# Will this change to a Trainium2 kernel pass its check?

The kernel runs 3 model parts in a row (retnet, hunyuan, clip) on the 8 cores of one Trainium2 chip. It is written with Tile and Bass and kept as a source tree under src/, which a build step joins into one file. The check builds it, runs it in the instruction-level simulator with the race detector on, and compares the outputs with a reference. The source before the change passes.

## The change

~~~diff
--- a/src/common/memory.py
+++ b/src/common/memory.py
@@ -93,8 +93,8 @@
         "sum_ps": "7",
     },
     "hunyuan": {
-        "cond": "5", "mod": "602", "heads": "7", "tp": "012", "qk": "34", "vv": "56", "tq": "7", "first_max": "012350123501",
-        "s": "017", "st": "24", "pv": "6", "memT": "01", "kv": "45", "kT": "6", "vectors": "6",
+        "cond": "5", "mod": "603", "heads": "7", "tp": "012", "qk": "34", "vv": "56", "tq": "7", "first_max": "013501351701",
+        "s": "017", "st": "24", "pv": "6", "memT": "62", "kT": "6", "vectors": "6",
         "own": "12", "mixT": "3", "acc": "012", "cq": "01", "css": "2", "cs": "34730147", "ctp": "5", "cpv": "6", "m2T": "2",
         "co": "017", "mean": "3", "gate": "56", "var": "4", "bup": "7", "up": "012345", "x2": "67", "dn": "012345",
     },
--- a/src/hunyuan/cross.py
+++ b/src/hunyuan/cross.py
@@ -7,25 +7,28 @@
 from src.hunyuan.qkv import rms_of
 @scoped
 def text_turn(L, g):
-    nc = L.nc
+    L.memp[g] = tp = L.bank("memT", [128, 4, 256], BF)
+    for kk in range(4):
+        turn(L.nc, tp[:, kk, :].rearrange("p (i c) -> p i c", i=2), [L.memx[:, i, 4 * g + kk::8] for i in range(2)], L.ident)
+def text_copy(L, g):
     if g == 0:
         L.memT = L.tile("memT", [128, 8, M_TXT], BF)
-    tp = L.bank("memT", [128, 4, 256], BF)
-    for kk in range(4):
-        turn(nc, tp[:, kk, :].rearrange("p (i c) -> p i c", i=2), [L.memx[:, i, 4 * g + kk::8] for i in range(2)], L.ident)
-    (nc.vector.tensor_copy if g else nc.scalar.copy)(L.memT[:, 4 * g:4 * g + 4, :], tp[:])
+    L.nc.scalar.copy(L.memT[:, 4 * g:4 * g + 4, :], L.memp[g][:])
 @scoped
-def text_kv(L, i):
+def text_kv(L, i, half):
     nc = L.nc
-    kv = L.bank("kv", [128, 2, SL])
-    for kt in range(8):
+    if half == 0:
+        L.kv = L.bank("s", [128, 2, SL])
+    for kt in range(4 * half, 4 * half + 4):
         lhs = L.memT[:, kt, 128 * i:128 * i + 128]
-        accumulate(nc, [(kv[:, j, :], lhs, w[:, kt, :], j == 0 and kt == 0, kt == 7) for j, w in enumerate(L.wckv)])
-    z = L.scratch("z", [128, 4, E])
-    bias = L.bckv[:].rearrange("p (a e) -> p a e", e=E)
-    nc.vector.tensor_tensor(z[:], kv[:].rearrange("p a (h e) -> p (a h) e", e=E), bias, ALU.add)
-    nc.vector.tensor_copy(L.vc[:, i, :, 0:E], z[:, 2:4, :])
-    L.kz[i] = z
+        accumulate(nc, [(L.kv[:, j, :], lhs, w[:, kt, :], j == 0 and kt == 0, kt == 7) for j, w in enumerate(L.wckv)])
+    if half:
+        L.kz[i] = L.scratch("z", [128, 4, E])
+        nc.scalar.copy(L.kz[i][:], L.kv[:].rearrange("p a (h e) -> p (a h) e", e=E))
+def text_bias(L, i):
+    z, bias = L.kz[i], L.bckv[:].rearrange("p (a e) -> p a e", e=E)
+    L.nc.vector.tensor_tensor(L.vc[:, i, :, 0:E], z[:, 2:4, :], bias[:, 2:4, :], ALU.add)
+    L.nc.vector.tensor_tensor(z[:, 0:2, :], z[:, 0:2, :], bias[:, 0:2, :], ALU.add)
 @scoped
 def text_norm(L, i):
     k, kn = L.kz[i][:, 0:2, :], L.scratch("zn", [128, 4, E], BF)[:, 0:2, :]
--- a/src/hunyuan/layer.py
+++ b/src/hunyuan/layer.py
@@ -7,13 +7,13 @@
 from src.hunyuan.config import D, E, H, HALF, HT, KT, M_TXT, NT, OWN, RUN, SL
 from src.hunyuan.cross import (
     add_b_co, alloc_cross, co_part, cq_group, cq_norm, cross_scores, cross_turn, cross_values, text_gain, text_kv,
-    text_norm, text_share, text_turn, turn_mix2,
+    text_bias, text_copy, text_norm, text_share, text_turn, turn_mix2,
 )
 from src.hunyuan.ffn import (
     COLUMNS, HALVES, alloc_ffn, centre, deviation, down_columns, down_finish, down_matmul, gate_rows, hand_rows, own_gate,
     move_gate, parts_sent, prepare_up, residual_rows, send_part, split_gate, up_first, up_second,
 )
-from src.hunyuan.loads import load_attention, load_co, load_cross, load_down, load_ffn
+from src.hunyuan.loads import load_attention, load_co, load_down, load_ffn
 from src.hunyuan.mod import finish_mod, part_mod2, share_mod2, share_mod345
 from src.hunyuan.oproj import o_group, residual_base, turn_mix
 from src.hunyuan.plan import ORDER_ATTENTION, ORDER_CROSS, ORDER_HEADS, ORDER_OUTPUT
@@ -26,8 +26,8 @@
     "m": qk_norm, "k": qk_turn, "h": turn_head_vectors,
     "own": lambda L: own_tokens(L), "part": lambda L, _: part_mod2(L), "mod": lambda L, i=345: share_mod2(L) if i == 2 else share_mod345(L), "e": first_max,
     "E": exp_scores, "V": weigh_values, "M": score_max, "R": max_row, "X": share_mix,
-    "w": lambda L, bank, n: L.warm_pe(bank, n), "memT": text_turn,
-    "kv": text_kv, "kn": text_norm, "vec": turn_vectors, "f": finish_mod, "base": residual_base, "mix": turn_mix,
+    "w": lambda L, bank, n: L.warm_pe(bank, n), "memT": text_turn, "memC": text_copy,
+    "kv": text_kv, "kz": text_bias, "kn": text_norm, "vec": turn_vectors, "f": finish_mod, "base": residual_base, "mix": turn_mix,
     "gain": text_gain, "share": text_share,
     "o": lambda L, i: o_group(L, 4 * i),
     "cq": cq_group, "bco": add_b_co, "cn": cq_norm, "cs": cross_scores, "cT": cross_turn, "cv": cross_values,
@@ -64,7 +64,6 @@
     with nc.named_scope("self_attention"):
         run_words(L, ORDER_ATTENTION, STEPS)
 def output(L):
-    load_cross(L)
     L.nc.scalar.preload_act_table_set("natural_log_exp_and_others")
     L.xpT = L.tile("xpT", [128, KT, OWN])
     L.x1T = L.tile("x1T", [128, KT, OWN])
--- a/src/hunyuan/loads.py
+++ b/src/hunyuan/loads.py
@@ -66,11 +66,9 @@
 def load_attention(L):
     L.wo = square(L, "w_o", *3 * (L.areas["w_o_a"],), *3 * (L.areas["w_o_b"],), inner=KT)
     L.wcq = square(L, "w_cq", *6 * (L.areas["w_cq"],))
+    L.wm345, mod = plan_wmod(L, "mod345_", 33 * 128, 33 * 128, L.areas["w_mod345"], pieces=3)
     o, cq = L.wo.loads("w_o"), L.wcq.loads("w_cq")
-    L.stream.later(o[:3] + cq[:3] + o[3:] + cq[3:])
-def load_cross(L):
-    L.wm345, mod = plan_wmod(L, "mod345_", 33 * 128, 33 * 128, L.areas["w_mod345"], pieces=3)
-    L.stream.later(mod, seen=L.mixg[1])
+    L.stream.later(o[:3] + cq[:3] + o[3:] + cq[3:] + mod)
 def load_co(L):
     L.wco = square(L, "w_co", *3 * (L.areas["w_co_a"],), *3 * (L.areas["w_co_b"],))
     L.stream.later(L.wco.loads("w_co"), seen=L.Vall)
--- a/src/hunyuan/plan.py
+++ b/src/hunyuan/plan.py
@@ -1,14 +1,14 @@
 ORDER_HEADS = """
 t01 D s2 a2 q0 Y4 s3 z0 n0 a3 q1 Y5 stores t23 z1 n1 h q2 k0 s4 part2 mod2 z2 n2 a4 q3 t4 k1 s5 z3 a5 q4 k2 n3 open z4 t5 n4
-q5 z5 k3 v5 n5 b5 own e000 e001 k4 m5 e002 e100 k5 e101 e010 e011 e012 memT0
+q5 z5 k3 v5 n5 b5 own e000 e001 k4 m5 e002 e100 memT0 memT1 k5 memC0 e101 e010 e011 e012 memC1
 """
 ORDER_ATTENTION = """
-R0 e102 e110 E00 e111 e112 E01 M200 R1 E02 M201 M202 E10 M210 M211 V00 E11 M212 E12 V01 V02 R2 M300 M301 E20 M302 V10 M310
-E21 M311 V11 M312 E22 V12 X0 R3 memT1 V20 E30 V21 E31 V22 E32 V30 V31 V32 X1
+R0 e102 e110 E00 e111 e112 E01 M200 kv00 R1 E02 M201 M202 E10 M210 M211 kv01 V00 E11 M212 E12 V01 V02 R2 M300 M301 E20 M302
+V10 M310 E21 M311 V11 M312 kv10 E22 V12 X0 R3 kz0 kn0 V20 E30 kv11 V21 E31 V22 E32 kz1 kn1 V30 V31 V32 X1
 """
-ORDER_OUTPUT = "kv0 kn0 kv1 kn1 vec f21 base mix0 gain share wco mix1 o0 o1 o2"
+ORDER_OUTPUT = "gain share vec f21 base w73 mod w73 mix0 wco w72 mix1 o0 o1 o2"
 ORDER_CROSS = """
-cq0 bco cq1 cn0 cq2 cn1 cs0 cq3 cn2 cs1 cT0 load cs2 mod cv0 cn3 cT1 cs3 w32 cv1 cT2 w22 mT0 cv2 cT3
+cq0 bco cq1 cn0 cq2 cn1 cs0 cq3 cn2 cs1 cT0 load cs2 w22 cv0 cn3 cT1 cs3 w32 cv1 cT2 w22 mT0 cv2 cT3
 co0 cv3 mT1 co1 mT2 f33 sg w41 co2
 """
 
--- a/src/hunyuan/qkv.py
+++ b/src/hunyuan/qkv.py
@@ -100,5 +100,5 @@
     nc.gpsimd.memset(L.V[:, :, :, E:E + 1], 1.0)
 def alloc_qkv_phase(L):
     L.hT = L.tile("hT", [128, KT, T], BF)
-    L.st, L.xn, L.acc, L.vv, L.z, L.rms, L.qn, L.kn, L.kz = ({} for _ in range(9))
+    L.st, L.xn, L.acc, L.vv, L.z, L.rms, L.qn, L.kn, L.kz, L.memp = ({} for _ in range(10))
 
--- a/src/retnet/layer.py
+++ b/src/retnet/layer.py
@@ -17,7 +17,7 @@
     "g": g_proj, "rope": rope, "V": evac_v, "G": evac_g, "s": scores, "fade": fade_scores, "pv": values,
     "ln": norm_stats, "gate": norm_gate, "M": chain(turn_mix, share_mix), "T": turn_mix, "m": share_mix,
     "o": out_proj, "r": residual, "O": chain(out_proj, residual), "X": send_x1,
-    "U": chain(second_rms, up_proj, gelu), "t": turn_hid, "D": down_proj, "Y": chain(add_parts, hand_rows),
+    "N": second_rms, "U": chain(up_proj, gelu), "t": turn_hid, "D": down_proj, "Y": chain(add_parts, hand_rows),
 }
 def start(program, ins, out):
     L = Layer(program, ins, out)
--- a/src/retnet/plan.py
+++ b/src/retnet/plan.py
@@ -13,6 +13,6 @@
 qk5 gate4 M4 rope5 O0 v5 V5 X0 O1 s5 fade5 g5 G5 X1
 """
 ORDER_LAST_MIX = "pv5 ln5 o2 gate5 r2 T5"
-FFN_FIRST, FFN_SECOND, FFN_THIRD = "O3 X2 U0 X3", "O4 t0 U1 X4 O5", "t1 U2 D1 t2 Y0 U3 D2 t3 Y1"
-FFN_LAST = ("U4", "D3 t4 Y2"), ("U5", "D4 t5 Y3")
+FFN_FIRST, FFN_SECOND, FFN_THIRD = "O3 X2 N0 U0 X3", ("O4 t0 N1 U1", "X4 O5"), "t1 N2 U2 D1 t2 N3 Y0 U3 D2 t3 N4 Y1"
+FFN_LAST = ("U4", "D3 t4 N5 Y2"), ("U5", "D4 t5 Y3")
 
--- a/src/schedule.py
+++ b/src/schedule.py
@@ -34,8 +34,10 @@
     retnet.open_ffn(r, [h.m01], ["m01"])
     retnet.feed_forward(r, FFN_FIRST)
     hunyuan_loads.prefetch_qkv(h, [r.x1r[b] for b in (2, 3, 3)])
-    retnet.feed_forward(r, FFN_SECOND)
-    silu_cond(h)
+    for i, order in enumerate(FFN_SECOND):
+        retnet.feed_forward(r, order)
+        if i == 0:
+            silu_cond(h)
     retnet.open_rows(r, *hunyuan.early_exchanges(h))
     h.rows_block = r.rows_block
     alloc_heads(h)
~~~

## Review

The diff gives memT banks 6 and 2, drops the kv entry, and makes text_kv take its accumulator from the entry s. Which bank lists do s, st, pv, mod, first_max and memT hold in src/common/memory.py, and which memory area stands there for w_mod345?

~~~text
$ cat -n src/common/memory.py | sed -n '1,80p'
1	END = 212832
2	AREAS = {"fixed": (0, 512)}
3	def place(layer, on, **sizes):
4	    at = AREAS[on][0] if isinstance(on, str) else on
5	    for name, size in sizes.items():
6	        AREAS[name if "." in name else f"{layer}.{name}"] = at, size
7	        at += size
8	place("retnet", 512, keep=20960)
9	place("retnet", 21504, w_o=16384, w_up=16384, landing=49152, small=2112, sends=5728, xts=24672, proj=56320, cycle=8192, attn=12288)
10	place("retnet", "retnet.landing", own_rows=1344, ga8=704, xown=22528, xr=16384, cs=3072, gap=3072, zero=1024, squares=1024)
11	place("retnet", "retnet.landing", part=24576, rows=24576)
12	place("retnet", "retnet.xts", xT=12288, xall=12384)
13	place("retnet", "retnet.xts", w_down=12288)
14	place("retnet", "retnet.proj", **{"hunyuan.w_mod01": 11264}, x1=4096)
15	place("retnet", 160512, recv=24576, tail=24704)
16	place("retnet", "retnet.sends", y=3072)
17	place("hunyuan", "retnet.keep", w_o_a=16896, own=4096)
18	place("hunyuan", "retnet.w_o", heads=8288, w_ck=2976, memx=4096, m2=512, hT=16896)
19	place("hunyuan", "retnet.w_o", gathered=16896, part=5632)
20	place("hunyuan", "hunyuan.part", w_o_b=14080, spare=1792)
21	place("hunyuan", "hunyuan.w_mod01", xn=11264)
22	place("hunyuan", "retnet.rows", x=24576)
23	place("hunyuan", "retnet.xall", w_qkv=11616)
24	place("hunyuan", "retnet.small", work=24640, middle=16896, text=13824, kept_a=32800, kept_b=18464, vectors=2784)
25	place("hunyuan", "hunyuan.work", lead=8288, pt=13824, mix=2112)
26	place("hunyuan", "retnet.w_down", w_mod2=8288)
27	place("hunyuan", "hunyuan.work", cross=24640)
28	place("hunyuan", "hunyuan.work", t4=2816, gap_t4=4352, xb=10688, u3=4608)
29	place("hunyuan", "hunyuan.text", gap_xn=2240, memT=4096, w_cv=3392, early=1920, m01=1024)
30	place("hunyuan", "hunyuan.text", second1=5184, second2=5888, gap_tok=640, x2tok=2112)
31	place("hunyuan", "retnet.landing", w_cq=30976, w_co_a=16896)
32	place("hunyuan", "hunyuan.middle", w_co_b=14080)
33	place("hunyuan", "hunyuan.w_o_a", w_up=16896)
34	place("hunyuan", "hunyuan.middle", w_mod345=16896)
35	place("hunyuan", "hunyuan.w_cq", w_down=16896, gate=5632, hid=9216, recv=16896)
36	place("hunyuan", "hunyuan.gate", part_b=5632)
37	place("hunyuan", 8192, part_c=5632, gsl2=704)
38	place("clip", "hunyuan.own", tokens_a=2816, **{"hunyuan.o_a": 1280})
39	place("clip", "hunyuan.recv", xn=5120)
40	place("clip", "hunyuan.w_up", late=15744, **{"hunyuan.o_b": 1152})
41	place("clip", "hunyuan.gathered", h0=6400, hid=6400, x=3200)
42	place("clip", "hunyuan.part", hm=6400, mix=2048, own=5120, temp=512)
43	place("clip", "hunyuan.spare", cols=1792)
44	place("clip", "hunyuan.w_down", w_up=25600, w_down=25600, gap_t4=768, smask=10240, probs=11008, other=7680)
45	place("clip", 135168, w_o_first=7680, pt=4096, recv=9600)
46	place("clip", "clip.recv", xn_a=2560)
47	place("clip", "clip.w_o_first", y=7680)
48	place("clip", "clip.tokens_a", ln=2816)
49	place("clip", "hunyuan.kept_a", w_qkv=20480, masks=2560, rows=960, tokens_bc=7680, yall=15360, ha=6400)
50	place("clip", "clip.tokens_bc", w_o=7680)
51	STAGES = {
52	    "retnet start": """
53	        fixed r.keep r.w_o r.w_up r.own_rows r.ga8 r.xown r.xr r.cs r.gap r.zero r.squares r.xT r.xall r.proj r.cycle r.attn""",
54	    "retnet attention": "fixed r.keep r.w_o r.w_up r.landing r.small r.sends r.w_down r.xall r.proj r.cycle r.attn",
55	    "retnet ffn": """
56	        fixed r.keep r.w_o r.w_up r.landing r.small r.sends r.w_down r.x1 r.recv r.tail
57	        h.w_mod01 h.w_qkv h.w_cv h.early h.m01 h.vectors""",
58	    "retnet rows": """
59	        fixed r.keep r.part r.rows r.small r.y r.w_down r.x1 r.recv r.tail
60	        h.m01 h.xn h.w_qkv h.heads h.w_ck h.memx h.m2 h.w_cv h.hT h.early h.vectors""",
61	    "hunyuan heads": """
62	        fixed h.hT h.own h.heads h.w_ck h.memx h.m2 h.m01 h.xn h.x h.w_qkv h.memT h.early h.w_mod2 h.w_cv h.kept_a h.kept_b h.vectors""",
63	    "hunyuan attention": """
64	        fixed h.w_o_a h.own h.heads h.w_ck h.memx h.m2 h.m01 h.w_o_b h.pt h.mix h.w_co_b h.memT h.w_cv h.kept_a h.kept_b h.vectors""",
65	    "hunyuan cross": "fixed h.w_o_a h.w_o_b h.w_cq h.w_co_a h.w_co_b h.cross h.second1 h.second2 h.x2tok h.kept_a h.kept_b h.vectors h.gathered",
66	    "hunyuan up": """
67	        fixed h.w_up h.gathered h.part h.w_down h.gate h.hid h.recv h.t4 h.xb h.u3 h.second2 h.x2tok h.kept_b h.vectors
68	        h.o_a c.xn_a
69	        c.tokens_a c.w_qkv c.masks c.rows c.tokens_bc c.cols c.other c.w_o_first""",
70	    "hunyuan down": """
71	        fixed h.part_c h.gsl2 h.o_a h.o_b h.part h.w_down h.part_b h.hid h.recv h.t4 h.x2tok h.kept_b h.vectors
72	        c.h0 c.hid c.x c.mix c.own c.temp c.smask c.probs c.pt c.xn_a
73	        c.tokens_a c.w_qkv c.masks c.rows c.tokens_bc c.cols c.other c.w_o_first""",
74	    "clip start": """
75	        fixed h.o_a h.o_b c.xn c.tokens_a c.h0 c.hid c.x c.hm c.mix c.own c.cols c.other c.w_o_first c.w_qkv c.masks c.rows
76	        c.tokens_bc c.yall c.ha""",
77	    "clip": """
78	        fixed h.o_a h.o_b c.late c.ln c.h0 c.hid c.x c.hm c.mix c.own c.cols c.w_up c.w_down c.other c.smask c.pt c.probs
79	        c.y c.recv c.temp c.w_qkv c.masks c.rows c.w_o c.yall c.ha""",
80	}
~~~

The listing stopped at line 80, so the bank table was not shown. It did show w_mod345 at hunyuan.middle (16896 bytes, line 34), where w_co_b also lies (line 32); w_mod345 is absent from the attention stage on lines 63 and 64. Where are bank entries memT, s, st, vv, tq, first_max and mod, and how is a bank string read?

~~~text
$ cat -n src/common/memory.py | sed -n '80,150p'
80	}
81	def check(stage, names):
82	    full = {"r": "retnet", "h": "hunyuan", "c": "clip"}
83	    spans = [(*AREAS[".".join(full.get(part, part) for part in name.split("."))], name) for name in names.split()]
84	    spans.sort()
85	    for (at, size, name), (start, _, other) in zip(spans, [*spans[1:], (END, 0, "the end")]):
86	        assert at % 32 == 0 and at + size <= start, (stage, name, other)
87	for item in STAGES.items():
88	    check(*item)
89	BANKS = {
90	    "retnet": {
91	        "v_ps": "076000", "g_ps": "543226", "qk_ps": "212613", "st_ps": "27175724", "mix_ps": "045341", "mixT_ps": "534660",
92	        "o_ps": "175767", "x1_ps": "532323", "u_ps": "454545", "hidT_ps": "111113", "d_ps": "0270" + 4 * "0267" + "6734",
93	        "sum_ps": "7",
94	    },
95	    "hunyuan": {
96	        "cond": "5", "mod": "602", "heads": "7", "tp": "012", "qk": "34", "vv": "56", "tq": "7", "first_max": "012350123501",
97	        "s": "017", "st": "24", "pv": "6", "memT": "01", "kv": "45", "kT": "6", "vectors": "6",
98	        "own": "12", "mixT": "3", "acc": "012", "cq": "01", "css": "2", "cs": "34730147", "ctp": "5", "cpv": "6", "m2T": "2",
99	        "co": "017", "mean": "3", "gate": "56", "var": "4", "bup": "7", "up": "012345", "x2": "67", "dn": "012345",
100	    },
101	    "clip": {"t": "120", "mm": "345", "s": "67"},
102	}
~~~

Lines 96 and 97 hold the old strings: mod 602, first_max 012350123501, s 017, st 24, memT 01, kv 45; how a string is stepped was not shown. Starting from L.bank and L.stream.later in the diff: where are bank, later, scratch and warm_pe defined, who calls them in src, and in which files?

~~~text
$ grep -rnE 'def (bank|later|scratch|warm_pe|scoped|tile|loads|plan_wmod|square|preload|mark|seen|turn|accumulate|run_words)\b|bank\("(s|st|mod|memT|kT|vectors|pv|qk|vv|tq|first_max|heads|cq|own|acc|mixT)"|wm345|\.later\(|scratch\("(z|zn)"|mixg' src
src/retnet/config.py:35:    **{f"rope{i}": ("proj", 1) for i in range(4)}, "pT": ("cycle", 2), "mixg": ("cycle", 2), "sg": ("cycle", 3),
src/retnet/config.py:40:TILES = "qk_ps v_ps g_ps qk V sg st_ps pT mix_ps ln mixg mixT mr o_ps x1 x1b x1s x1r rs2 u_ps hid hidT part recv rows"
src/retnet/startup.py:42:    def turn(self, key, pieces, move, room=None):
src/retnet/attn.py:35:    L.mixg[b] = mix = L.scratch("mixg", [P, DV], BF)
src/retnet/attn.py:45:    L.mixT[b] = turn_rows(L, L.mixg[b], "mixT")
src/retnet/loads.py:56:    L.stream.later(L.wo.loads("w_o") + L.wup.loads("w_up") + L.wdn.loads("w_down"), behind=L.sent_xt)
src/hunyuan/cross.py:13:    tp = L.bank("memT", [128, 4, 256], BF)
src/hunyuan/cross.py:24:    z = L.scratch("z", [128, 4, E])
src/hunyuan/cross.py:31:    k, kn = L.kz[i][:, 0:2, :], L.scratch("zn", [128, 4, E], BF)[:, 0:2, :]
src/hunyuan/cross.py:37:    tq = L.bank("kT", [128, 2, 2, 128], BF)
src/hunyuan/cross.py:57:    acc = L.bank("cq", [128, 4, OWN])
src/hunyuan/config.py:29:    "Kall": "kept_a", "Vall": "kept_a", "mixg": "kept_a", "kc": "kept_a", "vc": "kept_a", "x1T": "kept_a",
src/hunyuan/config.py:47:    def warm_pe(self, bank, n):
src/hunyuan/layer.py:43:    L.mixg = [L.tile(f"mixg{hf}", [HALF, 8, SL], BF) for hf in range(2)]
src/hunyuan/layer.py:45:    landing = [L.m345, L.Kall, L.Vall, *L.mixg, L.own]
src/hunyuan/attn.py:23:    row = L.bank("s", [128, 384])
src/hunyuan/attn.py:34:    st = L.bank("st", [128, 2, 512])
src/hunyuan/attn.py:42:        u["pv"] = L.bank("pv", [128, 3, E + 1])
src/hunyuan/attn.py:47:    L.block.broadcast(L.mixg[hf][:], L.units[2 * hf]["mix"][:], f"mix{hf}",
src/hunyuan/vectors.py:15:    ps = L.bank("heads", [128, 1, 32], BF)
src/hunyuan/vectors.py:25:    ps = L.bank("vectors", [128, 1, 96], BF)
src/hunyuan/mod.py:25:    ps = L.bank("mod", [128, len(pieces) * n, 2])
src/hunyuan/mod.py:65:    mod_matvec(L, L.wm345, COLS, part[:])
src/hunyuan/loads.py:22:def plan_wmod(L, key, c0, n, area, pieces=1):
src/hunyuan/loads.py:42:        L.stream.later(w.loads("w_qkv"), seen=arrived)
src/hunyuan/loads.py:48:    L.stream.later([Load("text", moves), *late_vectors(L, "vectors")], seen=arrived)
src/hunyuan/loads.py:63:    L.stream.later(plan, seen=seen)
src/hunyuan/loads.py:64:def square(L, name, *areas, inner=1):
src/hunyuan/loads.py:70:    L.stream.later(o[:3] + cq[:3] + o[3:] + cq[3:])
src/hunyuan/loads.py:72:    L.wm345, mod = plan_wmod(L, "mod345_", 33 * 128, 33 * 128, L.areas["w_mod345"], pieces=3)
src/hunyuan/loads.py:73:    L.stream.later(mod, seen=L.mixg[1])
src/hunyuan/loads.py:76:    L.stream.later(L.wco.loads("w_co"), seen=L.Vall)
src/hunyuan/loads.py:80:    L.stream.later(L.wup.loads("w_up") + L.wdn.loads("w_down")[:2])
src/hunyuan/loads.py:82:    L.stream.later(L.wdn.loads("w_down")[2:], seen=L.cAll[0])
src/hunyuan/qkv.py:41:    qk = L.acc[tt] = L.bank("qk", [128, 2, SL])
src/hunyuan/qkv.py:42:    vv = None if tt == LAST else L.bank("vv", [128, SL])
src/hunyuan/qkv.py:51:    L.vv[tt] = L.bank("vv", [128, SL])
src/hunyuan/qkv.py:55:    z = L.z[tt] = L.scratch("z", [128, 4, E])
src/hunyuan/qkv.py:69:    L.qn[tt] = L.scratch("zn", [128, 4, E], BF)[:]
src/hunyuan/qkv.py:74:    tq = L.bank("tq", [128, 4, 128], BF)
(60 lines in all)
~~~

The 40 lines shown of 60 name src/hunyuan/attn.py lines 23, 34, 42 and 47 as users of s, st, pv and mixg; bank and later themselves were not shown. The text accumulator now takes bank s. Who writes and reads s and st, how many banks does each step take, and which engine reads them?

~~~text
$ cat -n src/hunyuan/attn.py | sed -n '1,70p'
1	from src.common.matmul import product
2	from src.common.names import ACT, ALU, BF
3	from src.common.order import scoped
4	from src.common.softmax import negated_max, quotient
5	from src.hunyuan.config import E, NT, RUN, SL, T
6	def alloc_attention(L):
7	    L.units = [{"id": (hf, h), "neg": L.scratch("neg", [128, 3, 2])} for hf in range(2) for h in range(2)]
8	def alloc_mix(L):
9	    for hf in range(2):
10	        L.units[2 * hf]["mix"] = L.units[2 * hf + 1]["mix"] = L.scratch("mix", [128, 3, SL], BF)
11	def score_max(L, n, part, i, bank="s"):
12	    nc, u = L.nc, L.units[n]
13	    (hf, h), keys = u["id"], slice(part * T // 2, (part + 1) * T // 2)
14	    s = L.bank(bank, [128, 512])[:, 0:T // 2]
15	    product(nc, s, [(L.qT[:, h, 128 * (3 * hf + i):128 * (3 * hf + i) + 128], L.kT[:, h, keys])])
16	    negated_max(nc, u["neg"][:, i, part:part + 1], s)
17	@scoped
18	def first_max(L, n, part, i):
19	    score_max(L, n, part, i, "first_max")
20	def max_row(L, n):
21	    nc, u = L.nc, L.units[n]
22	    hf, h = u["id"]
23	    row = L.bank("s", [128, 384])
24	    neg = L.scratch("negb", [128, 3], BF)
25	    nc.vector.tensor_tensor(neg[:], u["neg"][:, :, 0], u["neg"][:, :, 1], ALU.min)
26	    for i in range(3):
27	        product(nc, row[96:97, 128 * i:128 * i + 128], [(neg[:, i:i + 1], L.ident[:])])
28	    nc.scalar.copy(L.qT[96:97, h, 384 * hf:384 * hf + 384], row[96:97, :])
29	def exp_scores(L, n, k):
30	    nc, u = L.nc, L.units[n]
31	    hf, h = u["id"]
32	    if k == 0:
33	        u["pt"] = L.scratch("pt", [128, NT, 384], BF)
34	    st = L.bank("st", [128, 2, 512])
35	    for j in range(2):
36	        product(nc, st[:, j, 0:384], [(L.kT[:, h, 128 * (2 * k + j):128 * (2 * k + j) + 128], L.qT[:, h, 384 * hf:384 * hf + 384])])
37	    nc.scalar.activation(u["pt"][:, 2 * k:2 * k + 2, :], st[:, :, 0:384], ACT.Exp)
38	def weigh_values(L, n, i):
39	    nc, u = L.nc, L.units[n]
40	    h = u["id"][1]
41	    if i == 0:
42	        u["pv"] = L.bank("pv", [128, 3, E + 1])
43	    product(nc, u["pv"][:, i, :], [(u["pt"][:, k, 128 * i:128 * i + 128], L.V[:, k, h, :]) for k in range(NT)])
44	    if i == 2:
45	        quotient(nc, u["mix"][:, :, E * h:E * h + E], u["pv"], L.scratch("rec", [128, 3])[:], E)
46	def share_mix(L, hf):
47	    L.block.broadcast(L.mixg[hf][:], L.units[2 * hf]["mix"][:], f"mix{hf}",
48	                      rearrange="R (S j) t f -> S (t j) R f", sizes={"j": RUN, "t": 3})
~~~

The previous grep did not show where bank and later are defined. The diff calls L.bank, L.scratch and L.stream.later, so their definitions decide slot reuse and load order. In which files of src do def bank, def scratch, def later, def tile, def scoped and the arena class lie?

~~~text
$ grep -rnE 'def (bank|later|scratch|warm_pe|scoped|tile|loads|run_words|issue|free|release|drop|run)\b|^class |tile_release|\.release\(|BANKS|AREAS' src
src/retnet/config.py:41:class Layer(Stages):
src/retnet/startup.py:9:class Start:
src/hunyuan/config.py:43:class Layer(Stages):
src/hunyuan/config.py:47:    def warm_pe(self, bank, n):
src/hunyuan/layer.py:49:    L.block.release("own")
src/schedule.py:17:def run(program, ins, outs):
src/common/handover.py:30:class LeftOver:
src/common/arena.py:1:from src.common.memory import AREAS, BANKS, END
src/common/arena.py:9:class Arena:
src/common/arena.py:18:    def bank(self, name, shape, dtype, b):
src/common/arena.py:21:class Banks:
src/common/arena.py:23:        self.arena, self.plan = arena, BANKS[layer]
src/common/arena.py:28:class GivenBanks(Banks):
src/common/arena.py:34:class Ring:
src/common/arena.py:43:class Area:
src/common/arena.py:46:        self.start, self.size = AREAS[name]
src/common/arena.py:53:    def tile(self, name, shape, dtype, at=None):
src/common/stream.py:5:class Load:
src/common/stream.py:12:class Gate:
src/common/stream.py:14:class Stream:
src/common/stream.py:62:    def later(self, plan, seen=None, behind=None):
src/common/order.py:13:def run_words(layer, order, steps):
src/common/order.py:22:def scoped(fn):
src/common/order.py:23:    def run(layer, *args, **kw):
src/common/memory.py:2:AREAS = {"fixed": (0, 512)}
src/common/memory.py:4:    at = AREAS[on][0] if isinstance(on, str) else on
src/common/memory.py:6:        AREAS[name if "." in name else f"{layer}.{name}"] = at, size
src/common/memory.py:83:    spans = [(*AREAS[".".join(full.get(part, part) for part in name.split("."))], name) for name in names.split()]
src/common/memory.py:89:BANKS = {
src/common/weights.py:9:class Tiled:
src/common/weights.py:29:    def loads(self, key):
src/common/exchange.py:6:class Exchange:
src/common/exchange.py:31:class Block:
src/common/exchange.py:62:    def release(self, slot):
src/common/program.py:5:class Constants:
src/common/program.py:18:class Program:
src/common/program.py:30:class Stages:
src/common/program.py:41:    def tile(self, name, shape, dtype=F32):
src/common/program.py:47:    def scratch(self, name, shape, dtype=F32):
src/common/arms.py:9:class Me:
(57 lines in all)
~~~

Attn.py line 14 takes one bank per score_max, from s unless first_max passes its own entry, line 23 one from s per max_row, and line 34 st of [128,2,512]; arena.py lines 18, 21 and 28 hold the bank code. How does a bank string step, does a st tile take one bank or several, and who waits when a bank is retaken?

~~~text
$ cat -n src/common/arena.py | sed -n '1,75p'
1	from src.common.memory import AREAS, BANKS, END
2	from src.common.names import F32
3	BANK = 2048
4	def size_of(shape, dtype):
5	    size = 4 if dtype == F32 else 2
6	    for n in shape[1:]:
7	        size *= n
8	    return -(-size // 32) * 32
9	class Arena:
10	    def __init__(self, tc, stack):
11	        self.sbuf = stack.enter_context(tc.sbuf_pool(name="arena", bufs=1))
12	        self.psum = stack.enter_context(tc.psum_pool(name="banks", bufs=1))
13	        self.serial = 0
14	    def at(self, name, shape, dtype, offset):
15	        assert offset + size_of(shape, dtype) <= END, name
16	        self.serial += 1
17	        return self.sbuf.tile(shape, dtype, name=f"{name}_{self.serial}", offset=offset)
18	    def bank(self, name, shape, dtype, b):
19	        self.serial += 1
20	        return self.psum.tile(shape, dtype, name=f"{name}_{self.serial}", offset=BANK * b)
21	class Banks:
22	    def __init__(self, arena, layer):
23	        self.arena, self.plan = arena, BANKS[layer]
24	        self.taken = dict.fromkeys(self.plan, 0)
25	    def __call__(self, name, shape, dtype=F32):
26	        k, self.taken[name] = self.taken[name], self.taken[name] + 1
27	        return self.arena.bank(name, shape, dtype, int(self.plan[name][k % len(self.plan[name])]))
28	class GivenBanks(Banks):
29	    given = ()
30	    def __call__(self, name, shape, dtype=F32):
31	        b, *self.given = self.given
32	        assert str(b) in self.plan[name], name
33	        return self.arena.bank(name, shape, dtype, b)
34	class Ring:
35	    def __init__(self, arena, name, first, size, n, shape, dtype):
36	        self.arena, self.name, self.first, self.size, self.n = arena, name, first, size, n
37	        self.shape, self.dtype, self.turn = shape, dtype, 0
38	    def next(self, shape=None, dtype=None):
39	        shape, dtype = shape or self.shape, dtype or self.dtype
40	        assert size_of(shape, dtype) <= self.size, self.name
41	        k, self.turn = self.turn, (self.turn + 1) % self.n
42	        return self.arena.at(self.name, shape, dtype, self.first + k * self.size)
43	class Area:
44	    def __init__(self, arena, name):
45	        self.arena, self.name = arena, name
46	        self.start, self.size = AREAS[name]
47	        self.used, self.rings = 0, {}
48	    def take(self, name, size, at=None):
49	        if at is None:
50	            at, self.used = self.used, self.used + size
51	        assert at + size <= self.size, (self.name, name, at, size, self.size)
52	        return self.start + at
53	    def tile(self, name, shape, dtype, at=None):
54	        return self.arena.at(name, shape, dtype, self.take(name, size_of(shape, dtype), at))
55	    def ring(self, name, shape, dtype, n, at=None, room=None):
56	        size = room or size_of(shape, dtype)
57	        return Ring(self.arena, name, self.take(name, n * size, at), size, n, shape, dtype)
58	    def turn(self, name, shape, dtype, n=2, room=None):
59	        if name not in self.rings:
60	            self.rings[name] = self.ring(name, shape, dtype, n, room=room)
61	        return self.rings[name].next(shape, dtype)
~~~

Arena lines 23 to 27 step each string by one per take, modulo its length; st of 4096 bytes covers two banks. R0, M200, kv00, R1, M201, M202 then give s banks 0, 1, 7, 0, 1, 7, with kv01 later. Does Stages in program.py pass L.bank straight on, and who ends a tile?

~~~text
$ cat -n src/common/program.py | sed -n '1,75p'
1	from src.common.arena import Area, Arena
2	from src.common.exchange import Exchange
3	from src.common.names import ALU, BF, F32, P
4	from src.common.stream import Stream
5	class Constants:
6	    def __init__(self, tc, arena):
7	        self.nc, area = tc.nc, Area(arena, "fixed")
8	        self.ident = area.tile("ident", [P, P], BF)
9	        self.ones = area.tile("ones", [P, P], BF)
10	    def make(self):
11	        nc = self.nc
12	        nc.gpsimd.memset(self.ident[:], 0.0)
13	        nc.gpsimd.affine_select(
14	            out=self.ident[:], in_=self.ident[:], compare_op=ALU.not_equal, fill=1.0,
15	            base=0, pattern=[[-1, P]], channel_multiplier=1,
16	        )
17	        nc.vector.memset(self.ones[:], 1.0)
18	class Program:
19	    def __init__(self, tc, stack):
20	        self.tc, self.nc = tc, tc.nc
21	        self.arena = Arena(tc, stack)
22	        self.consts = Constants(tc, self.arena)
23	        self.stream = Stream(tc)
24	        self.exchange = Exchange(tc)
25	        self.ranks = {}
26	    def rank(self, engine):
27	        if engine not in self.ranks:
28	            self.ranks[engine] = engine.partition_id()
29	        return self.ranks[engine]
30	class Stages:
31	    def __init__(self, program, layer, ins, out, area_of, rotating, more=()):
32	        self.program, self.tc, self.nc, self.ins, self.out = program, program.tc, program.nc, ins, out
33	        self.arena, self.stream, self.exchange = program.arena, program.stream, program.exchange
34	        self.ident, self.ones = program.consts.ident, program.consts.ones
35	        self.area_of, self.rotating = area_of, rotating
36	        every = {*more, *area_of.values(), *(place[0] for place in rotating.values())}
37	        self.areas = {name: Area(self.arena, f"{layer}.{name}") for name in sorted(every)}
38	        self.t = {"ident": self.ident, "ones": self.ones}
39	    def area_for(self, name):
40	        return self.areas[next(area for start, area in self.area_of.items() if name.startswith(start))]
41	    def tile(self, name, shape, dtype=F32):
42	        self.t[name] = self.area_for(name).tile(name, shape, dtype)
43	        return self.t[name]
44	    def reuse(self, name, shape, dtype, slot):
45	        self.t[name] = self.area_for(slot).turn(slot, shape, dtype, 1)
46	        return self.t[name]
47	    def scratch(self, name, shape, dtype=F32):
48	        area, n, *room = self.rotating[name]
49	        return self.areas[area].turn(name, shape, dtype, n, *room)
~~~

Stages holds the areas and has tile, reuse and scratch; it neither assigns L.bank nor ends a tile. So what happens when pool.tile takes an offset that an earlier tile still covers must be in the library. Where does lib/concourse treat overlapping offsets, slot release and use after release for tile pools?

~~~text
$ grep -rnE 'overlap|after release|released|deadlock|Deadlock|def (release|tile|_release|alloc_tile|tile_release)\b|wait_for_release|offset: *(int|Optional)' lib/concourse/tile.py
(library or docs, not printed)
~~~

The grep pointed to lib/concourse/tile.py line 1581 for the def tile, line 93 for a deadlock text about slot state and line 2724 for _released. Does this def tile, with an explicit offset, release the tile that covers that offset or make the new one wait until the old one's last access?

~~~text
$ cat -n lib/concourse/tile.py | sed -n '1578,1657p'
(library or docs, not printed)
~~~

Lines 1581 to 1647 build a single-tile pool and take no offset, so they did not answer. The pool's rule for placed tiles is still needed: bank 7 given to kv00 and, three s takes later, to M202. Where do the docs describe a placed tile, overlap and release?

~~~text
$ grep -rnE 'offset=.*(overlap|tile|slot|place)|(placed|explicit offset|at an offset).*|overlap.*(tile|slot|releas)|(tile|slot).*overlap|stale (tile|handle)|use.after.(release|free)' docs
(library or docs, not printed)
~~~

The grep pointed to docs/trainium-docs/programming-models/02-tile.md lines 48 to 61 for tiles placed by hand: they may overlap, and a first write waits on earlier tiles there. What does the page say of an older tile touched again after a newer one took its bytes?

~~~text
$ cat -n docs/trainium-docs/programming-models/02-tile.md | sed -n '44,66p'
(library or docs, not printed)
~~~

The page says a placed tile's first write waits for the last use of the tiles that were written on its bytes before it. M202 would wait for the kv01 matmuls and copy. Does src fix instruction order (manual_schedule or a scope), and which Banks class stands behind L.bank?

~~~text
$ grep -rnE 'manual_schedule|schedule=|priority|TileContext|Banks\(|\.bank =|\.given|with layer\.|tc\.(block|critical|in_order|scope)|named_scope\(' src
src/retnet/config.py:44:        self.bank = Banks(self.arena, "retnet")
src/hunyuan/config.py:46:        self.bank = Banks(self.arena, "hunyuan")
src/hunyuan/layer.py:64:    with nc.named_scope("self_attention"):
src/schedule.py:18:    with program.tc.manual_schedule():
src/common/arena.py:28:class GivenBanks(Banks):
src/common/arena.py:31:        b, *self.given = self.given
src/common/stream.py:43:        with self.nc.named_scope("load_" + name), self.tc.tile_critical(name="load_" + name, done=done):
src/common/order.py:25:        with layer.nc.named_scope(tag):
src/common/planner.py:47:    def __init__(self, name, gen, priority):
src/common/planner.py:48:        self.name, self.gen, self.priority = name, gen, priority
src/common/planner.py:71:def run(k, gens, priority, block):
src/common/planner.py:88:                tuned = priority.get(s.name, ())
src/common/planner.py:90:                options.append((at, rank, s.priority, s))
src/common/planner.py:107:            k.bank.given = [number for _, number in taken]
src/clip/config.py:78:        self.bank = GivenBanks(self.arena, "clip")
src/clip/vectors.py:55:    k.bank.given = [1]
~~~

The last grep showed manual_schedule at src/schedule.py line 18 and plain Banks("hunyuan") at src/hunyuan/config.py line 46, so bank strings step as arena.py line 26 counts, and the instruction order is likely the written one. Does the check stop because M202 takes bank 7 before kv01 has finished in it?

## Verdict

1. The change moves the text products into attention, splits them into kv00, kv01, kv10 and kv11, and takes their accumulator from s instead of kv. The tile taken at half 0 stays live until the scalar copy after half 1.
2. Before, text_kv ran in ORDER_OUTPUT as one step on its own string 45, with no other take between its matmuls.
3. Now arena.py lines 26 and 27 give s="017" one bank per take: R0 0, M200 1, kv00 7, R1 0, M201 1, M202 7. kv01 comes after M211. M202 (attn.py lines 14 and 15) therefore takes bank 7 while the text accumulator is half filled.
4. By the Tile page, M202's first write waits for the last use of the older tile, which is the scalar copy behind kv01. kv01's matmuls stand behind M202 on the same matmul stream; schedule.py line 18 sets manual_schedule, so likely nothing moves them forward. That is a cycle, and it weighs most.
5. memT: banks 6 and 2 are held until memC0 and memC1. The first_max takes between are 0, 1, 3 and 5, k5 takes 7, and st first takes 2 and 3 at E00, after memC1. On the lines shown, this closes memT.
6. Open: w_mod345 shares hunyuan.middle with w_co_b (memory.py lines 32 and 34), and its load lost seen=mixg[1]; stream.py, the mod bank order and the retnet word split were not opened. These weigh less than step 4.

Forecast: deadlock.

## The check

~~~text
tile_stack_retnet_hunyuan_clip_b.py: 50 modules, 3125 lines
E   concourse.bass_interp.DeadlockException: Deadlock detected!
E   Tile s_494_3297 (needed by I-3298, InstMatmult from src/common/matmul.py:6) is waiting for a slot of tag 'offset=14336 bytes=2048 bufs=1 align_bytes=32' of pool 'banks' (bufs=1); all of that tag's slots are held by s_489_3274.
E   If the tiles on a line above must be live at the same time, raise bufs= for their tag or give some of them another tag.
E   If tiles on the same bytes must be live at the same time, give one of them other bytes, for example with offset= or a larger ring window.
Core 0 deadlocked waiting for tile slot s_494_3297 (space=PSUM, bytes=262144, tag=Some("offset=14336 bytes=2048 bufs=1 align_bytes=32_banks_98")) in I-3298
(cores stuck: [0]; every core's waits and its program are in check.log)
1 failed
~~~

## Finding the cause

The forecast of a deadlock held: s_494 waits for bank 7 (offset 14336), held by s_489. Bank 6 carries pv only from V00 on, after kv01, so a separate kv string may serve. Where do the rotating entries z and zn, which the moved text steps use, and pt and mix lie, and with how many slots?

~~~text
$ cat -n src/hunyuan/config.py | sed -n '1,60p'
1	from src.common.arena import Banks
2	from src.common.matmul import warm
3	from src.common.names import EVERY, F32
4	from src.common.program import Stages
5	T, D, H, E = 768, 1408, 16, 88
6	KT = D // 128
7	NT = T // 128
8	M_TXT, D_TXT = 256, 1024
9	HID = 6144 // 8
10	HT = HID // 128
11	SL = D // 8
12	OWN = T // 8
13	HALF = OWN // 2
14	RUN = 16
15	SCALE = 0.106600358
16	EPS = 1e-6
17	def input_shard_spec():
18	    cols, rows, vec = (None, EVERY), (EVERY, None), (EVERY,)
19	    return {
20	        "cond": cols, "w_mod": rows,
21	        "w_q": cols, "w_k": cols, "w_v": cols, "b_q": vec, "b_k": vec, "b_v": vec,
22	        "w_ck": cols, "w_cv": cols, "b_ck": vec, "b_cv": vec,
23	        "w_up": cols, "b_up": vec, "w_down": rows,
24	    }
25	AREA_OF = {
26	    "cond": "early", "b01": "early", "bqkv": "early", "sil": "early", "part01": "early",
27	    "hrows": "early", "m01": "m01", "mod01": "m01", "m2": "m2", "own": "own", "memx": "memx", "memT": "memT", "w_ck": "w_ck", "w_cv": "w_cv",
28	    "vrows": "vectors", "bckv": "vectors",
29	    "Kall": "kept_a", "Vall": "kept_a", "mixg": "kept_a", "kc": "kept_a", "vc": "kept_a", "x1T": "kept_a",
30	    "x1b": "kept_a", "mixT": "kept_a", "qT": "heads", "kT": "heads", "V": "heads", "hT": "hT",
31	    "qc": "second1", "cT": "second1", "x2rows": "second2", "rall": "second2", "x2tok": "x2tok", "cAll": "gathered",
32	    "mix2": "cross", "x2b": "cross", "csq": "cross", "gate": "gate", "hid": "hid", "xb": "xb", "recv": "recv",
33	    "part_a": "part", "part_b": "part_b", "part_c": "part_c", "gsl2": "gsl2",
34	    "": "kept_b",
35	}
36	ROTATING = {
37	    "xh": ("xn", 4), "pt": ("pt", 3), "mix": ("mix", 2), "u": ("kept_a", 2), "p": ("cross", 2), "cpt": ("cross", 2),
38	    "q2": ("cross", 2), "u3": ("u3", 3), "t4": ("t4", 1),
39	    **{name: ("kept_b", 2) for name in ("sq", "rec", "cneg", "crec")}, "lnst": ("kept_b", 3), "z": ("kept_b", 3),
40	    **{name: ("kept_b", 4) for name in ("ss", "zn", "neg", "negb")},
41	}
42	PLACED = "w_o_a w_o_b w_mod01 w_mod2 w_mod345 w_qkv w_cq w_co_a w_co_b w_up w_down o_a o_b"
43	class Layer(Stages):
44	    def __init__(self, program, ins, out):
45	        super().__init__(program, "hunyuan", ins, out, AREA_OF, ROTATING, PLACED.split())
46	        self.bank = Banks(self.arena, "hunyuan")
47	    def warm_pe(self, bank, n):
48	        warm(self.nc, self.arena.bank("warm", [128, 512], F32, bank)[:], self.wide[:, 0:128], self.wide[:], n)
~~~

Config line 39 puts z in kept_b with three slots and line 40 zn with four, away from pt, which is in its own area. That closes scratch sharing. How does the changed cross.py take the accumulator and the kT bank, and in which steps do they begin and end?

~~~text
$ cat -n src/hunyuan/cross.py | sed -n '1,62p'
1	from src.common.matmul import accumulate, product, turn
2	from src.common.names import ACT, ALU, BF, each
3	from src.common.norm import rsqrt_ln
4	from src.common.order import scoped
5	from src.common.softmax import exp_rows, negated_max, quotient
6	from src.hunyuan.config import D, E, H, HALF, KT, M_TXT, OWN, SL
7	from src.hunyuan.qkv import rms_of
8	@scoped
9	def text_turn(L, g):
10	    L.memp[g] = tp = L.bank("memT", [128, 4, 256], BF)
11	    for kk in range(4):
12	        turn(L.nc, tp[:, kk, :].rearrange("p (i c) -> p i c", i=2), [L.memx[:, i, 4 * g + kk::8] for i in range(2)], L.ident)
13	def text_copy(L, g):
14	    if g == 0:
15	        L.memT = L.tile("memT", [128, 8, M_TXT], BF)
16	    L.nc.scalar.copy(L.memT[:, 4 * g:4 * g + 4, :], L.memp[g][:])
17	@scoped
18	def text_kv(L, i, half):
19	    nc = L.nc
20	    if half == 0:
21	        L.kv = L.bank("s", [128, 2, SL])
22	    for kt in range(4 * half, 4 * half + 4):
23	        lhs = L.memT[:, kt, 128 * i:128 * i + 128]
24	        accumulate(nc, [(L.kv[:, j, :], lhs, w[:, kt, :], j == 0 and kt == 0, kt == 7) for j, w in enumerate(L.wckv)])
25	    if half:
26	        L.kz[i] = L.scratch("z", [128, 4, E])
27	        nc.scalar.copy(L.kz[i][:], L.kv[:].rearrange("p a (h e) -> p (a h) e", e=E))
28	def text_bias(L, i):
29	    z, bias = L.kz[i], L.bckv[:].rearrange("p (a e) -> p a e", e=E)
30	    L.nc.vector.tensor_tensor(L.vc[:, i, :, 0:E], z[:, 2:4, :], bias[:, 2:4, :], ALU.add)
31	    L.nc.vector.tensor_tensor(z[:, 0:2, :], z[:, 0:2, :], bias[:, 0:2, :], ALU.add)
32	@scoped
33	def text_norm(L, i):
34	    k, kn = L.kz[i][:, 0:2, :], L.scratch("zn", [128, 4, E], BF)[:, 0:2, :]
35	    L.nc.vector.tensor_tensor(kn, k, each(rms_of(L, k), E), ALU.mult)
36	    L.kn[i] = kn
37	@scoped
38	def text_gain(L):
39	    nc = L.nc
40	    tq = L.bank("kT", [128, 2, 2, 128], BF)
41	    turn(nc, tq[:].rearrange("p h i k -> p (h i) k"), [L.kn[i][:, h, :] for h in range(2) for i in range(2)], L.ident)
42	    nc.scalar.activation(L.kc[0:E, :, :].rearrange("p h (i k) -> p h i k", i=2), tq[0:E, :, :, :], ACT.Copy, scale=L.gk[:, 1:2])
43	def text_share(L):
44	    L.block.broadcast(L.Kall[0:E], L.kc[0:E], "k", repeat="R p h k -> S p R h k")
45	    L.block.broadcast(L.Vall[:], L.vc[:], "v", repeat="R p t h e -> S p R t h e")
46	PARTS = (0, 5), (5, 8), (8, KT)
47	def alloc_cross(L):
48	    L.mix2 = L.tile("mix2", [OWN, H, E], BF)
49	    L.mix2T = L.tile("mix2T", [128, KT, OWN], BF)
50	    L.x2b = L.tile("x2b", [128, KT, OWN], BF)
51	    L.csq = L.tile("csq", [128, 2, KT, HALF], BF)
52	    L.rq = L.tile("rq", [OWN, H])
53	    L.cq2, L.cp, L.cpT = {}, {}, {}
54	def add_b_co(L):
55	    b0 = L.vcol["b_co"]
56	    L.nc.vector.tensor_tensor(L.x1T[:], L.x1T[:], each(L.vecT[:, b0:b0 + KT], OWN), ALU.add)
57	@scoped
58	def cq_group(L, g):
59	    nc = L.nc
60	    acc = L.bank("cq", [128, 4, OWN])
61	    split = 8 if g == 0 else KT
62	    slots = []
~~~

Cross.py lines 20 to 27 hold one accumulator per text half from half 0 to the copy at half 1; kT bank 6 is taken in text_gain, after V32. The gain and mod words also moved ahead of others. In layer.py, what do the words, the load calls and the landing tiles fix about that order?

~~~text
$ cat -n src/hunyuan/layer.py | sed -n '20,95p'
20	from src.hunyuan.qkv import (
21	    alloc_qkv_phase, ln_apply, ln_stats, qk_bias, qk_norm, qk_rms, qk_turn, qkv_matmul, turn_tiles, v_bias, v_matmul,
22	)
23	from src.hunyuan.vectors import setup_constants, turn_head_vectors, turn_vectors
24	STEPS = {
25	    "t": turn_tiles, "s": ln_stats, "a": ln_apply, "q": qkv_matmul, "v": v_matmul, "z": qk_bias, "b": v_bias, "n": qk_rms,
26	    "m": qk_norm, "k": qk_turn, "h": turn_head_vectors,
27	    "own": lambda L: own_tokens(L), "part": lambda L, _: part_mod2(L), "mod": lambda L, i=345: share_mod2(L) if i == 2 else share_mod345(L), "e": first_max,
28	    "E": exp_scores, "V": weigh_values, "M": score_max, "R": max_row, "X": share_mix,
29	    "w": lambda L, bank, n: L.warm_pe(bank, n), "memT": text_turn, "memC": text_copy,
30	    "kv": text_kv, "kz": text_bias, "kn": text_norm, "vec": turn_vectors, "f": finish_mod, "base": residual_base, "mix": turn_mix,
31	    "gain": text_gain, "share": text_share,
32	    "o": lambda L, i: o_group(L, 4 * i),
33	    "cq": cq_group, "bco": add_b_co, "cn": cq_norm, "cs": cross_scores, "cT": cross_turn, "cv": cross_values,
34	    "wco": load_co, "load": load_ffn, "sg": split_gate, "mT": turn_mix2, "co": co_part,
35	}
36	def early_exchanges(L):
37	    L.m2 = L.tile("m2", [128, 8, KT])
38	    return [L.m2], ["m2", "m2_read"]
39	def open_first(L):
40	    L.m345 = L.tile("m345", [128, 8, 3 * KT])
41	    L.Kall = L.tile("Kall", [128, 8, 2, M_TXT], BF)
42	    L.Vall = L.tile("Vall", [128, 8, 2, 2, E + 1], BF)
43	    L.mixg = [L.tile(f"mixg{hf}", [HALF, 8, SL], BF) for hf in range(2)]
44	    L.own = L.tile("own", [OWN, D], BF)
45	    landing = [L.m345, L.Kall, L.Vall, *L.mixg, L.own]
46	    L.block = L.first = L.exchange.open(landing, ["m345", "own", "k", "v", "mix0", "mix1"], reads=1, stream="ffn")
47	def own_tokens(L):
48	    own_rows(L.block, L.own[:], L.x, "own", RUN)
49	    L.block.release("own")
50	def prepare(L):
51	    alloc_qkv_phase(L)
52	    setup_constants(L)
53	def heads(L, more):
54	    alloc_attention(L)
55	    run_words(L, ORDER_HEADS, STEPS | more)
56	def attention(L):
57	    nc = L.nc
58	    L.kc = L.tile("kc", [128, 2, M_TXT], BF)
59	    L.vc = L.tile("vc", [128, 2, 2, E + 1], BF)
60	    nc.gpsimd.memset(L.vc[:, :, :, E:E + 1], 1.0)
61	    nc.gpsimd.memset(L.kc[64:128, :, :], 0.0)
62	    alloc_mix(L)
63	    load_attention(L)
64	    with nc.named_scope("self_attention"):
65	        run_words(L, ORDER_ATTENTION, STEPS)
66	def output(L):
67	    L.nc.scalar.preload_act_table_set("natural_log_exp_and_others")
68	    L.xpT = L.tile("xpT", [128, KT, OWN])
69	    L.x1T = L.tile("x1T", [128, KT, OWN])
70	    L.x1b = L.tile("x1b", [128, KT, OWN], BF)
71	    L.mixT = L.tile("mixT", [128, KT, OWN], BF)
72	    run_words(L, ORDER_OUTPUT, STEPS)
73	def open_second(L):
74	    L.rstd = L.tile("rstd", [128, OWN])
75	    L.qc = L.tile("qc", [E, H, OWN], BF)
76	    L.cT = L.tile("cT", [128, 2, KT, HALF], BF)
77	    L.x2rows = L.tile("x2rows", [OWN, D], BF)
78	    L.rall = L.tile("rall", [128, 8, OWN])
79	    L.x2tok = L.tile("x2tok", [128, NT, SL], BF)
80	    L.cAll = [L.tile("cAll", [128, 8, KT, HALF], BF) for _ in range(2)]
81	    L.block = L.exchange.open([*L.cAll, L.rall, L.x2tok], numbered(c=3) + ["rall", "x2"])
82	def cross(L):
83	    open_second(L)
84	    L.x2T = L.xpT
85	    alloc_cross(L)
86	    run_words(L, ORDER_CROSS, STEPS)
87	def second_norm(L, open_next):
88	    centre(L)
89	    for i, (k0, k1) in enumerate(((0, 3), (3, KT))):
90	        L.block.broadcast(L.cAll[0][:, :, k0:k1, :], L.cT[:, 0, k0:k1, :], f"c{i}", repeat="R p m t -> S p R m t")
91	    for g in (0, 4, 8):
92	        gate_rows(L, g)
93	    deviation(L)
94	    L.block.broadcast(L.rall[:], L.rstd[:], "rall", repeat="R p t -> S p R t")
95	    L.block.broadcast(L.cAll[1][:], L.cT[:, 1, :, :], "c2", repeat="R p m t -> S p R m t")
~~~

Layer.py lines 45 and 46 open one block with slots m345, own, k, v, mix0 and mix1, and line 83 opens the second one later, in cross. The mod word now runs in output, before that second block. Which bank, block and landing does share_mod345 use?

~~~text
$ cat -n src/hunyuan/mod.py | sed -n '15,85p'
15	    nc.scalar.activation(t[:, 0:1], c[:, 0:1], ACT.Tanh, scale=0.5)
16	    nc.scalar.activation(t[0:48, 1:2], c[0:48, 1:2], ACT.Tanh, scale=0.5)
17	    nc.vector.tensor_scalar(t[:], t[:], 0.5, 0.5, ALU.mult, ALU.add)
18	    nc.vector.tensor_tensor(t[:, 0:1], t[:, 0:1], c[:, 0:1], ALU.mult)
19	    nc.vector.tensor_tensor(t[0:48, 1:2], t[0:48, 1:2], c[0:48, 1:2], ALU.mult)
20	    split(nc, L.sil, t[:])
21	def natural_log(L):
22	    L.nc.scalar.preload_act_table_set("natural_log_exp_and_others")
23	def mod_matmuls(L, pieces, cols, part, at_once=None):
24	    nc, n = L.nc, len(cols)
25	    ps = L.bank("mod", [128, len(pieces) * n, 2])
26	    for k, rows in ((0, 128), (1, 48)):
27	        slots = [(ps[:, i * n + j, :], w[k][:, c], L.sil[0:rows, k, :], i + j + k == 0, k == 1)
28	                 for i, w in enumerate(pieces) for j, c in enumerate(cols)]
29	        step = at_once if at_once and k == 0 else len(slots)
30	        for at in range(0, len(slots), step):
31	            accumulate(nc, slots[at:at + step])
32	            if step < len(slots):
33	                yield
34	    nc.vector.tensor_reduce(part, ps[:], AX.X, ALU.add)
35	@scoped
36	def mod_matvec(L, pieces, cols, part):
37	    for _ in mod_matmuls(L, pieces, cols, part):
38	        pass
39	def mod_finish(L, every, dst, bias):
40	    nc = L.nc
41	    nc.vector.tensor_reduce(dst, every.rearrange("p r t -> p t r"), AX.X, ALU.add)
42	    nc.vector.tensor_tensor(dst, dst, bias, ALU.add)
43	def mod01_tiles(L):
44	    L.m01 = L.tile("m01", [128, 8, 2 * KT])
45	    L.part01 = L.tile("part01", [128, 2 * KT])
46	    L.mod01 = L.tile("mod01", [128, 2 * KT])
47	def matmuls_mod01(L):
48	    return mod_matmuls(L, L.wm01, [slice(t, D, KT) for t in range(KT)], L.part01[:], at_once=2)
49	def share_mod01(L, block, matmuls):
50	    for _ in matmuls:
51	        pass
52	    block.broadcast(L.m01[:], L.part01[:], "m01", repeat="R p t -> S p R t")
53	def finish_mod01(L):
54	    mod_finish(L, L.m01[:], L.mod01[:], L.b01[:].rearrange("p i t -> p (i t)"))
55	    L.nc.vector.tensor_scalar(L.mod01[:, KT:], L.mod01[:, KT:], 1.0, None, ALU.add)
56	def part_mod2(L):
57	    L.part2 = L.tile("part2", [128, KT])
58	    mod_matvec(L, L.wm2, COLS, L.part2[:])
59	def share_mod2(L):
60	    L.rows_block.broadcast(L.m2[:], L.part2[:], "m2", read="m2_read", repeat="R p t -> S p R t")
61	def mod2_sent(L):
62	    L.rows_block.wait_reads("m2_read", 1, [L.part2])
63	def share_mod345(L):
64	    part = L.tile("part345", [128, 3 * KT])
65	    mod_matvec(L, L.wm345, COLS, part[:])
66	    L.first.broadcast(L.m345[:], part[:], "m345", repeat="R p t -> S p R t")
67	def finish_mod(L, i, n):
68	    every = L.m2[:] if i == 2 else L.m345[:, :, (i - 3) * KT:(i - 3 + n) * KT]
69	    at = slice((i - 2) * KT, (i - 2 + n) * KT)
70	    mod_finish(L, every, L.modT[:, at], L.vecT[:, at])
~~~

Mod.py lines 63 to 66 send through L.first, which line 46 of layer.py opened, and take the third mod bank, 3. The w_mod345 load now enters the stream in load_attention without a seen gate. How does src/common/stream.py order loads, gates and seen between later calls?

~~~text
$ cat -n src/common/stream.py | sed -n '1,80p'
1	from contextlib import contextmanager
2	from dataclasses import dataclass, field
3	from src.common.order import after, seen_by
4	@dataclass
5	class Load:
6	    key: str
7	    moves: list
8	    tiles: list = field(default_factory=list)
9	    lane: str = "bulk"
10	    after: str = ""
11	@dataclass
12	class Gate:
13	    sem: object
14	class Stream:
15	    RING = 30
16	    def __init__(self, tc):
17	        self.tc, self.nc = tc, tc.nc
18	        self.queues = {"bulk": tc.nc.sync, "early": tc.nc.scalar, "own": tc.nc.gpsimd}
19	        self.ring = [tc.alloc_semaphore(f"stream{i}") for i in range(self.RING)]
20	        self.gates = 0
21	        self.sems = {}
22	        self.flight = []
23	    def gate(self):
24	        self.gates += 1
25	        return self.tc.alloc_semaphore(f"gate{self.gates}")
26	    def take(self, keys):
27	        assert len(keys) <= self.RING, keys
28	        taken = dict(zip(keys, self.ring))
29	        self.ring = self.ring[len(keys):] + self.ring[:len(keys)]
30	        return taken
31	    @contextmanager
32	    def section(self, name, plan, done=None):
33	        loads = [x for x in plan if isinstance(x, Load)]
34	        counts = {}
35	        for x in loads:
36	            counts[x.key] = counts.get(x.key, 0) + 16 * len(x.moves)
37	        own = dict.fromkeys(x.key for x in loads if x.lane == "own")
38	        self.sems = self.take([key for key in counts if key not in own])
39	        done = {} if done is None else done
40	        for key, sem in self.sems.items():
41	            done[sem, counts[key]] = [t for x in loads if x.key == key for t in x.tiles]
42	        self.sems |= {key: self.tc.alloc_semaphore(f"own_{key}") for key in own}
43	        with self.nc.named_scope("load_" + name), self.tc.tile_critical(name="load_" + name, done=done):
44	            for item in plan:
45	                if isinstance(item, Gate):
46	                    self.nc.sync.wait_ge(item.sem, 1)
47	                    continue
48	                queue = self.queues[item.lane]
49	                if item.after:
50	                    queue.wait_ge(self.sems[item.after], counts[item.after])
51	                for out, src in item.moves:
52	                    queue.dma_start(out=out, in_=src).then_inc(self.sems[item.key], 16)
53	            yield self.sems
54	    def load(self, name, plan, seen=None):
55	        if seen is not None:
56	            seen_by(self.nc.sync, [seen])
57	        with self.section(name, plan):
58	            pass
59	    def hold(self, engine, key):
60	        with self.tc.tile_critical(name=f"hold_{key}", done={}):
61	            engine.wait_ge(self.sems[key], 16)
62	    def later(self, plan, seen=None, behind=None):
63	        if seen is not None:
64	            seen_by(self.nc.sync, [seen])
65	        for item in plan:
66	            for out, src in item.moves:
67	                dma = self.queues[item.lane].dma_start(out=out, in_=src)
68	                if behind is not None:
69	                    after(self.tc, dma, behind, "loads go between the exchanges")
70	    def paced(self, out, src, depth, due=None):
71	        dma = self.nc.sync.dma_start(out=out, in_=src)
72	        if len(self.flight) >= depth:
73	            after(self.tc, dma, self.flight[-depth], "limit the weight loads in flight")
74	        if due is not None:
75	            after(self.tc, dma, due, "pace the weight stream")
76	        self.flight.append(dma)
77	        return dma
~~~

Stream.py lines 62 to 69 issue the loads of one later call in written order, each on its lane, behind a behind argument where one is given, while a seen tile is waited for only on nc.sync (lines 63 and 64); load_attention now gives neither. The gain word now stands before vec. Where are gk, bckv and wckv written and read, so that gain and text_bias do not depend on vec?

~~~text
$ grep -rnE 'L\.(gk|bckv|wckv|wide|vrows|memp|kz)\b' src/hunyuan
src/hunyuan/cross.py:10:    L.memp[g] = tp = L.bank("memT", [128, 4, 256], BF)
src/hunyuan/cross.py:16:    L.nc.scalar.copy(L.memT[:, 4 * g:4 * g + 4, :], L.memp[g][:])
src/hunyuan/cross.py:24:        accumulate(nc, [(L.kv[:, j, :], lhs, w[:, kt, :], j == 0 and kt == 0, kt == 7) for j, w in enumerate(L.wckv)])
src/hunyuan/cross.py:26:        L.kz[i] = L.scratch("z", [128, 4, E])
src/hunyuan/cross.py:27:        nc.scalar.copy(L.kz[i][:], L.kv[:].rearrange("p a (h e) -> p (a h) e", e=E))
src/hunyuan/cross.py:29:    z, bias = L.kz[i], L.bckv[:].rearrange("p (a e) -> p a e", e=E)
src/hunyuan/cross.py:34:    k, kn = L.kz[i][:, 0:2, :], L.scratch("zn", [128, 4, E], BF)[:, 0:2, :]
src/hunyuan/cross.py:42:    nc.scalar.activation(L.kc[0:E, :, :].rearrange("p h (i k) -> p h i k", i=2), tq[0:E, :, :, :], ACT.Copy, scale=L.gk[:, 1:2])
src/hunyuan/vectors.py:9:    L.wide = L.tile("wide", [128, 512], BF)
src/hunyuan/vectors.py:10:    nc.vector.memset(L.wide[:], 1.0)
src/hunyuan/vectors.py:18:    L.gk = L.tile("gk", [E, 2])
src/hunyuan/vectors.py:21:        nc.vector.scalar_tensor_tensor(L.gk[:, i:i + 1], q, SCALE, k, ALU.mult, ALU.mult)
src/hunyuan/vectors.py:27:    as_columns(nc, ps, L.vrows[:], L.ident, L.vecT[:])
src/hunyuan/loads.py:45:    L.wckv = [L.tile(n, [128, 8, SL], BF) for n in ("w_ck", "w_cv")]
src/hunyuan/loads.py:46:    moves = [(w[:], L.ins[n].rearrange("(p t) n -> p t n", t=8)) for w, n in zip(L.wckv, ("w_ck", "w_cv"))]
src/hunyuan/loads.py:51:    L.vrows = L.tile("vrows", [83, 128], BF)
src/hunyuan/loads.py:55:        rows.append(as_rows(L.vrows, at, ins[name][lo:lo + 128 * n]))
src/hunyuan/loads.py:58:    L.bckv = L.tile("bckv", [128, 2 * SL], BF)
src/hunyuan/loads.py:59:    spread = [on_every(L.bckv[:, i * SL:(i + 1) * SL], ins[n]) for i, n in enumerate(("b_ck", "b_cv"))]
src/hunyuan/loads.py:60:    return [Load(key, rows, [L.vrows[:]]), Load(key, spread, [L.bckv[:]])]
src/hunyuan/qkv.py:80:        nc.vector.tensor_scalar(k, tq[0:E, 2:4, :], L.gk[:, 0:1], None, ALU.mult)
src/hunyuan/qkv.py:83:        nc.scalar.activation(k, tq[0:E, 2:4, :], ACT.Copy, scale=L.gk[:, 0:1])
src/hunyuan/qkv.py:103:    L.st, L.xn, L.acc, L.vv, L.z, L.rms, L.qn, L.kn, L.kz, L.memp = ({} for _ in range(10))
~~~

The grep showed gk made at vectors.py line 18 and written at line 21, away from the vec step on vrows at line 27, and bckv loaded at loads.py line 59, so neither gain nor text_bias needs vec. Does the check pass once the text accumulator has a string of its own, banks 6 and 1?

The message names s_494, written from matmul.py line 6, waiting for offset 14336, which is bank 7 times 2048, held by s_489. The change made text_kv (cross.py line 21) take its accumulator from s="017". Takes in written order are R0 0, M200 1, kv00 7, R1 0, M201 1, M202 7; M202's is the third s take after kv00's. M202 must wait for the copy at cross.py line 27, which comes behind the kv01 matmuls. Those stand after M202 in the order that manual_schedule fixes, so the wait closes on itself. The take from s and the split of text_kv into halves around M201 to M211 set it off.

~~~diff
--- a/src/common/memory.py
+++ b/src/common/memory.py
@@ -94,7 +94,7 @@
     },
     "hunyuan": {
         "cond": "5", "mod": "603", "heads": "7", "tp": "012", "qk": "34", "vv": "56", "tq": "7", "first_max": "013501351701",
-        "s": "017", "st": "24", "pv": "6", "memT": "62", "kT": "6", "vectors": "6",
+        "s": "017", "st": "24", "pv": "6", "memT": "62", "kv": "61", "kT": "6", "vectors": "6",
         "own": "12", "mixT": "3", "acc": "012", "cq": "01", "css": "2", "cs": "34730147", "ctp": "5", "cpv": "6", "m2T": "2",
         "co": "017", "mean": "3", "gate": "56", "var": "4", "bup": "7", "up": "012345", "x2": "67", "dn": "012345",
     },
--- a/src/hunyuan/cross.py
+++ b/src/hunyuan/cross.py
@@ -18,7 +18,7 @@
 def text_kv(L, i, half):
     nc = L.nc
     if half == 0:
-        L.kv = L.bank("s", [128, 2, SL])
+        L.kv = L.bank("kv", [128, 2, SL])
     for kt in range(4 * half, 4 * half + 4):
         lhs = L.memT[:, kt, 128 * i:128 * i + 128]
         accumulate(nc, [(L.kv[:, j, :], lhs, w[:, kt, :], j == 0 and kt == 0, kt == 7) for j, w in enumerate(L.wckv)])
~~~

The build should order everything and the check should likely pass. kv00 holds bank 6 from after memC0 until the copy before V00; kv10 holds bank 1 after M311, and the later R3 takes bank 0. Loads and the mod order were read in part, so a further fault there is possible.

~~~text
tile_stack_retnet_hunyuan_clip_b.py: 50 modules, 3125 lines
Relative error of output 0 in the simulator: 4.580e-03
Relative error of output 1 in the simulator: 5.366e-03
Relative error of output 2 in the simulator: 6.734e-03
1 passed
~~~

The fix was run again with one part left out at a time (lines of the changed kernel):
- src/common/memory.py:97: needed; without it: E   KeyError: 'kv'
- src/hunyuan/cross.py:21: needed; without it: E   concourse.bass_interp.DeadlockException: Deadlock detected!

## Why

The build stopped in Tile's scheduler because text_kv took its accumulator from s="017" (src/hunyuan/cross.py line 21) and needed it until the scalar copy at line 27, behind kv01's matmuls. The takes of s run kv00 7, R1 0, M201 1, M202 7. M202's matmul waits for bank 7, while kv01's matmuls, which the copy needs, are written after it under manual_schedule (src/schedule.py line 18). The message bears this out: s_494 waits for offset 14336, held by s_489. With kv="61" the check passed; with line 21 put back to s, a deadlock returned.

In the runs that reached Tile's scheduler, the build deadlocked where, in the written order, another tile took the text accumulator's bank between its first matmul and the copy that reads it, and held where no such take fell between.

Read before the verdict: src/common/memory.py:1-80, src/common/memory.py:80-150, src/hunyuan/attn.py:1-70, src/common/arena.py:1-75, src/common/program.py:1-75, lib/concourse/tile.py:1578-1657, docs/trainium-docs/programming-models/02-tile.md:44-66.
